# Will this change to a Trainium2 kernel pass its check?

The kernel runs 3 model parts in a row (vitl, musicgen, llama1b) on the 8 cores of one Trainium2 chip. It is written with Tile and Bass and kept as a source tree under src/, which a build step joins into one file. The check builds it, runs it in the instruction-level simulator with the race detector on, and compares the outputs with a reference. The source before the change passes.

## The change

~~~diff
--- a/src/llama1b/config.py
+++ b/src/llama1b/config.py
@@ -4,6 +4,7 @@
 MINE = 24
 SENDERS = 4
 PAIRS = 4
-PIECES = 2
+HT = 8
+CHUNKS = 4
 OUT = 256
 
--- a/src/llama1b/down.py
+++ b/src/llama1b/down.py
@@ -1,26 +1,54 @@
 from src.common import exchange, rank0
-from src.common.dims import P
+from src.common.dims import HALF, P
 from src.common.order import whole
-from src.llama1b.config import L, OUT, PIECES, ROWS, SENDERS
-def run(k):
-    nc, w, (sliced, mm, out) = k.nc, k.stream.w[L + "w_down"], k.s_heads[:3]
-    ps = k.banks.f(6)[:ROWS, :OUT]
-    done = {(sliced, 1): whole(k.rawAll), (mm, 1): whole(*k.hidAll, *w.pieces, k.ident, k.raw), (out, 1): whole(k.lown, k.banks.t[6])}
+from src.llama1b.config import CHUNKS, HT, L, OUT, ROWS
+def shares(k):
+    nc, w, (mm, even, odd) = k.nc, k.stream.w[L + "w_down"], k.s_heads[:3]
+    bank = lambda n: k.banks.f(n)[:ROWS, :]
+    hid = lambda m: k.hid[m // 2][:, m % 2 * ROWS : (m % 2 + 1) * ROWS]
+    done = {(mm, CHUNKS): whole(*k.hid, *w.pieces, k.selected, k.hi)}
+    for n in range(CHUNKS):
+        done[(even if n % 2 == 0 else odd, n // 2 + 1)] = whole(k.lpart[n], k.banks.t[n])
+    def products(n, first, last):
+        for m in range(first, last):
+            one = nc.tensor.matmul(bank(n), hid(m), w.at(m)[:, HALF * n : HALF * (n + 1)], start=False, stop=m == HT - 1)
+        if last == HT:
+            one.then_inc(mm, 1)
     with k.tc.tile_critical(name="llama_down", done=done):
-        nc.gpsimd.tensor_copy(k.raw[:].rearrange("p b (r t) -> p b r t", r=SENDERS), k.rawAll[:, :SENDERS, :].rearrange("p r (b t) -> p b r t", b=2)).then_inc(sliced, 1)
-        nc.tensor.wait_ge(sliced, 1)
-        for b in range(2):
-            nc.tensor.matmul(ps[:, b * P : (b + 1) * P], k.raw[:, b, :], k.ident[:], start=b == 0, stop=False, skip_group_check=True)
-        for g in range(PIECES):
+        for n in range(CHUNKS):
+            nc.tensor.matmul(bank(n), k.selected[:, n % 2, :ROWS], k.hi[:], start=True, stop=False)
+        for n in range(2):
+            products(n, 0, HT - 2)
+        for n in range(CHUNKS):
+            products(n, HT - 2 if n < 2 else 0, HT)
+            out, src = k.lpart[n][:], bank(n).rearrange("p (s f) -> p s f", s=8)
+            if n % 2:
+                nc.scalar.wait_ge(mm, n + 1)
+                nc.scalar.copy(out, src).then_inc(odd, 1)
+            else:
+                nc.vector.wait_ge(mm, n + 1)
+                nc.vector.tensor_copy(out, src).then_inc(even, 1)
+def opened(k):
+    return exchange.opened(k, [t[:] for t in k.lparts])
+def send(k, cc):
+    for n in range(CHUNKS):
+        exchange.scatter(cc, n, k.lparts[n][:], k.lpart[n][:])
+def total(k):
+    nc, (mm, out) = k.nc, k.s_mlp[:2]
+    width = OUT // CHUNKS
+    ps = k.banks.f(4)[:ROWS, :OUT]
+    done = {(mm, 1): whole(*k.lparts, k.ident), (out, 1): whole(k.lown, k.banks.t[4])}
+    with k.tc.tile_critical(name="llama_total", done=done):
+        for n in range(CHUNKS):
             for r in range(8):
-                for i in range(4):
-                    last = (g, r, i) == (PIECES - 1, 7, 3)
-                    one = nc.tensor.matmul(ps, k.hidAll[g][:, r, i * ROWS : (i + 1) * ROWS], w.at(8 * r + 4 * g + i), start=False, stop=last, skip_group_check=True)
+                one = nc.tensor.matmul(ps[:, width * n : width * (n + 1)], k.ident[:ROWS, :ROWS], k.lparts[n][:, r, :], start=r == 0, stop=r == 7)
         one.then_inc(mm, 1)
         nc.vector.wait_ge(mm, 1)
         nc.vector.tensor_copy(k.lown[:], ps).then_inc(out, 1)
 def store(k):
     with exchange.opened(k, [k.lall[:]]) as cc:
         rank0.send(k, cc, [[k.lall[:, r, :]] for r in range(8)], [k.lown[:]])
-    k.nc.sync.dma_start(out=k.outs[2].rearrange("p (r f) -> p r f", r=8), in_=k.lall[:])
+    out = k.outs[2].rearrange("p (n r f) -> p n r f", n=CHUNKS, r=8)
+    for n in range(CHUNKS):
+        k.nc.sync.dma_start(out=out[:, n], in_=k.lall[:, :, OUT // CHUNKS * n : OUT // CHUNKS * (n + 1)])
 
--- a/src/llama1b/gate_up.py
+++ b/src/llama1b/gate_up.py
@@ -1,14 +1,14 @@
-from src.common import exchange, warm
+from src.common import warm
 from src.common.dims import ACT, ALU, KT, P
 from src.common.order import whole
-from src.llama1b.config import L, PAIRS, PIECES, ROWS, SENDERS
+from src.llama1b.config import L, PAIRS, ROWS, SENDERS
 def run(k):
     nc, w, (mm, silu, hid) = k.nc, k.stream.w, k.s_attend[:3]
     weights = w[L + "w_gate"], w[L + "w_up"]
     tokens = lambda kt: k.uAll[:, :SENDERS, kt, :]
     used = [p for x in weights for p in x.pieces[: KT // x.step]]
     pair = lambda g: k.banks.f(4 + g % 2)[:, : 4 * ROWS].rearrange("p (i t) -> p i t", i=4)
-    done = {(mm, PAIRS): whole(k.uAll, *used) + warm.spun(k), (silu, PAIRS): []} | {(hid, 2 * g + 2): whole(k.hid[g]) for g in range(PIECES)}
+    done = {(mm, PAIRS): whole(k.uAll, *used) + warm.spun(k), (silu, PAIRS): []} | {(hid, g + 1): whole(k.hid[g]) for g in range(PAIRS)}
     done[(hid, PAIRS)] += whole(*k.silu, *k.banks.t[4:6])
     with k.tc.tile_critical(name="llama_gate_up", done=done):
         warm.spin(k, 12)
@@ -27,10 +27,5 @@
                 nc.scalar.wait_ge(hid, g - 1)
             nc.scalar.activation(k.silu[g % 2][:], pair(g)[:, 0:2, :], ACT.Silu).then_inc(silu, 1)
             nc.vector.wait_ge(silu, g + 1)
-            nc.vector.tensor_tensor(k.hid[g // 2][:].rearrange("p (i t) -> p i t", i=4)[:, g % 2 * 2 : g % 2 * 2 + 2, :], pair(g)[:, 2:4, :], k.silu[g % 2][:], ALU.mult).then_inc(hid, 1)
-def opened(k):
-    return exchange.opened(k, [t[:] for t in k.hidAll])
-def send(k, cc):
-    for g in range(PIECES):
-        exchange.gather(cc, g, k.hidAll[g][:], k.hid[g][:])
+            nc.vector.tensor_tensor(k.hid[g][:].rearrange("p (i t) -> p i t", i=2), pair(g)[:, 2:4, :], k.silu[g % 2][:], ALU.mult).then_inc(hid, 1)
 
--- a/src/llama1b/plan.py
+++ b/src/llama1b/plan.py
@@ -1,16 +1,15 @@
 from src.common.dims import F32, KT, P
-from src.llama1b.config import MINE, OUT, PIECES, ROWS
+from src.llama1b.config import CHUNKS, MINE, OUT, PAIRS, ROWS
 def place(k):
     ar = k.arena
     k.uOwn = ar.place("uOwn", [P, KT, MINE])
-    k.rawOwn = ar.place("rawOwn", [P, 8, 2 * MINE])
     at = ar.mid
     k.uAll = ar.place("uAll", [P, 8, KT, MINE], offset=at)
-    k.rawAll = ar.place("rawAll", [P, 8, 2 * MINE], offset=at + 3072)
-    k.raw = ar.place("raw", [P, 2, ROWS], offset=at + 3840)
-    k.silu = [ar.place(f"silu{i}", [P, 2, ROWS], F32, offset=at + 4224 + 768 * i) for i in range(2)]
-    k.hid = [ar.place(f"hid{g}", [P, 4 * ROWS], offset=at + 5760 + 768 * g) for g in range(PIECES)]
-    k.hidAll = [ar.place(f"hidAll{g}", [P, 8, 4 * ROWS], offset=ar.big + 6144 * g) for g in range(PIECES)]
+    k.silu = [ar.place(f"silu{i}", [P, 2, ROWS], F32, offset=at + 3072 + 768 * i) for i in range(2)]
+    k.hid = [ar.place(f"hid{g}", [P, 2 * ROWS], offset=at + 4608 + 384 * g) for g in range(PAIRS)]
+    at, width = ar.big, OUT // CHUNKS
+    k.lpart = [ar.place(f"lpart{n}", [ROWS, 8, width], offset=at + 1024 * n) for n in range(CHUNKS)]
+    k.lparts = [ar.place(f"lparts{n}", [ROWS, 8, width], offset=at + 4096 + 1024 * n) for n in range(CHUNKS)]
     k.lown = ar.place("lown", [ROWS, OUT], offset=ar.wide)
     k.lall = ar.place("lall", [ROWS, 8, OUT])
 
--- /dev/null
+++ b/src/llama1b/residual.py
@@ -0,0 +1,19 @@
+from concourse import bass
+from src.common.dims import ALU, P
+from src.common.order import whole
+from src.llama1b.config import MINE
+def place(k):
+    k.selected = k.arena.place("selected", [P, 2, 8 * MINE])
+    k.odd_rows = k.arena.place("odd_rows", [P, 2, MINE], offset=k.arena.mid)
+def build(k, pid):
+    pool, made = k.nc.gpsimd, k.s_rows
+    with k.tc.tile_critical(name="llama_residual", done={(made, 4): whole(k.odd_rows), (made, 6): whole(k.selected)}):
+        pool.memset(k.odd_rows[:], 0.0).then_inc(made, 1)
+        pool.memset(k.selected[:], 0.0).then_inc(made, 1)
+        for c in range(2):
+            pool.wait_ge(made, c + 2)
+            pool.affine_select(k.odd_rows[:, c, :], k.odd_rows[:, c, :], pattern=[[-2, MINE]], channel_multiplier=1, base=-64 * c - 1, compare_op=ALU.not_equal, fill=1.0).then_inc(made, 1)
+        pool.wait_ge(made, 4)
+        for c in range(2):
+            pool.tensor_copy(k.selected[:, c, bass.ds(pid * MINE, MINE)], k.odd_rows[:, c, :]).then_inc(made, 1)
+
--- a/src/llama1b/rows.py
+++ b/src/llama1b/rows.py
@@ -1,14 +1,13 @@
 from src.common import exchange, fold, rownorm, warm
 from src.common.dims import ACT, ALU, HALF, KT, OWN, P, PAD
 from src.common.order import whole
-from src.llama1b.config import MINE
 def run(k):
     nc, v, ready, hi, y = k.nc, k.nc.vector, k.s_fold, k.s_pair[0], k.banks.f(rownorm.Y)
-    st, root, scaled, turn, out, raw = k.s_norm
+    st, root, scaled, turn, out, _ = k.s_norm
     column = lambda i, n=1: k.stats[:, i : i + n]
     done = {(ready, 1): whole(*k.parts, k.lo), (hi, 1): whole(k.hi), (st, 6): whole(k.st6, k.swap), (root, 2): whole(k.eps_rms)}
-    done |= {(scaled, 1): whole(k.stats, k.root, k.banks.t[rownorm.Y]), (turn, 2): whole(k.hn) + warm.spun(k)}
-    done |= {(out, 2): whole(k.uOwn, k.banks.t[2]), (raw, 4): whole(k.rawOwn, k.banks.t[3])}
+    done |= {(scaled, 1): whole(k.stats, k.root, k.banks.t[rownorm.Y]), (turn, 1): whole(k.hn) + warm.spun(k)}
+    done |= {(out, 2): whole(k.uOwn, k.banks.t[2])}
     with k.tc.tile_critical(name="llama_rows", done=done):
         nc.scalar.preload_act_table_set(rownorm.TABLE)
         fold.rows(k, [k.hi, k.lo], None, ready, 10)
@@ -33,24 +32,16 @@
         v.wait_ge(hi, 1)
         v.wait_ge(root, 2)
         v.tensor_scalar(k.hn[:], y, k.root[:], None, ALU.mult).then_inc(scaled, 1)
-        turned = [k.banks.h(2 + i)[:, :HALF].rearrange("p (j r) -> p j r", j=4) for i in range(2)]
-        for i, (rows, sem) in enumerate(((k.hn, scaled), (k.hi, hi))):
-            nc.tensor.wait_ge(sem, 1)
-            for j in range(4):
-                one = nc.tensor.transpose(turned[i][:, j, :], rows[:, j * P : (j + 1) * P], k.ident[:])
-            one.then_inc(turn, 1)
-        odd = lambda i, c: turned[i][:, :, PAD * c + 1 : PAD * c + OWN : 2]
+        turned = k.banks.h(2)[:, :HALF].rearrange("p (j r) -> p j r", j=4)
+        nc.tensor.wait_ge(scaled, 1)
+        for j in range(4):
+            one = nc.tensor.transpose(turned[:, j, :], k.hn[:, j * P : (j + 1) * P], k.ident[:])
+        one.then_inc(turn, 1)
         v.wait_ge(turn, 1)
         for c in range(2):
-            v.tensor_copy(k.uOwn[:, 4 * c : 4 * c + 4, :], odd(0, c)).then_inc(out, 1)
-        v.wait_ge(turn, 2)
-        for c in range(2):
-            for twice in range(2):
-                at = 4 * twice + 2 * c
-                v.tensor_copy(k.rawOwn[:, at : at + 2, :].rearrange("p s (b t) -> p (s b) t", b=2), odd(1, c)).then_inc(raw, 1)
+            v.tensor_copy(k.uOwn[:, 4 * c : 4 * c + 4, :], turned[:, :, PAD * c + 1 : PAD * c + OWN : 2]).then_inc(out, 1)
 def opened(k):
-    return exchange.opened(k, [exchange.flat(k.uAll), k.rawAll[:]])
+    return exchange.opened(k, [exchange.flat(k.uAll)])
 def send(k, cc):
     exchange.gather(cc, 0, exchange.flat(k.uAll), exchange.flat(k.uOwn))
-    exchange.scatter(cc, 1, k.rawAll[:], k.rawOwn[:])
 
--- a/src/main.py
+++ b/src/main.py
@@ -5,9 +5,9 @@
 def input_shard_spec():
     spec = {}
     for name in ("vitl_w_q", "vitl_w_k", "vitl_w_v", "vitl_w_up", "musicgen_w_q", "musicgen_w_k", "musicgen_w_v", "musicgen_w_ck", "musicgen_w_cv",
-                 "musicgen_w_up", "llama1b_w_gate", "llama1b_w_up", "llama1b_w_down"):
+                 "musicgen_w_up", "llama1b_w_gate", "llama1b_w_up"):
         spec[name] = COLS
-    for name in ("vitl_w_down", "musicgen_w_down"):
+    for name in ("vitl_w_down", "musicgen_w_down", "llama1b_w_down"):
         spec[name] = ROWS
     for name in ("vitl_b_q", "vitl_b_k", "vitl_b_v", "vitl_b_up"):
         spec[name] = (EVERYONE,)
--- a/src/schedule.py
+++ b/src/schedule.py
@@ -1,7 +1,7 @@
 from src import weights
 from src.common import affine, consts, heads, mlp, outproj, rownorm, rows_out, selfattn, vectors
 from src.common.stream import Stream
-from src.llama1b import combine, down, gate_up
+from src.llama1b import combine, down, gate_up, residual
 from src.llama1b import plan as llama_plan
 from src.llama1b import rows as llama_rows
 from src.musicgen import blocks as musicgen
@@ -23,6 +23,7 @@
     finish.place(k)
     musicgen_plan.place(k)
     llama_plan.place(k)
+    residual.place(k)
     rows_out.place(k)
     k.stream = Stream(k)
     k.go, k.s_pool = k.sems("stream", "go pool")
@@ -41,7 +42,7 @@
     consts.build(k)
     load(weights.START[:1])
     vectors.load(k, vectors.REST, k.nc.sync, k.s_kept)
-    inputs.rows(k)
+    residual.build(k, inputs.rows(k))
     load(weights.START[1:])
     load(weights.VITL_OUT, (k.go, 2))
     load(weights.VITL_FEED_FORWARD, (k.go, 3))
@@ -82,12 +83,13 @@
         llama_rows.run(k)
         llama_rows.send(k, cc)
     rows_out.keep(k)
-    with gate_up.opened(k) as cc:
-        gate_up.run(k)
-        gate_up.send(k, cc)
     rows_out.send(k, 1)
     rows_out.store(k, 0)
     rows_out.store(k, 1)
-    down.run(k)
+    with down.opened(k) as cc:
+        gate_up.run(k)
+        down.shares(k)
+        down.send(k, cc)
+    down.total(k)
     down.store(k)
 
--- a/src/vitl/inputs.py
+++ b/src/vitl/inputs.py
@@ -23,4 +23,5 @@
         sync.dma_start(out=k.mem[:], in_=k.ins["musicgen_mem"][:, :]).then_inc(mem, 16)
         for i, name in enumerate(("b_o", "b_down")):
             sync.dma_start(out=k.bias_rows[32 * i : 32 * i + 1, :], in_=k.ins[L + name].rearrange("(a f) -> a f", a=1)).then_inc(mem, 16)
+    return pid
 
~~~

## Review

The change moves the llama1b down projection to row-sharded weights with new tiles selected, odd_rows, lpart and lparts. In which order does src/schedule.py place tiles and run the phases?

~~~text
$ cat -n src/schedule.py | sed -n '1,80p'
1	from src import weights
2	from src.common import affine, consts, heads, mlp, outproj, rownorm, rows_out, selfattn, vectors
3	from src.common.stream import Stream
4	from src.llama1b import combine, down, gate_up
5	from src.llama1b import plan as llama_plan
6	from src.llama1b import rows as llama_rows
7	from src.musicgen import blocks as musicgen
8	from src.musicgen import cross
9	from src.musicgen import plan as musicgen_plan
10	from src.musicgen import source
11	from src.vitl import blocks as vitl
12	from src.vitl import finish, inputs, norm_in
13	from src.vitl import plan as vitl_plan
14	def place(k):
15	    k.col, k.cols, k.vec_rows = {}, [], []
16	    vitl_plan.place(k)
17	    rownorm.place(k)
18	    heads.place(k)
19	    selfattn.place(k)
20	    outproj.place(k)
21	    affine.place(k)
22	    mlp.place(k)
23	    finish.place(k)
24	    musicgen_plan.place(k)
25	    llama_plan.place(k)
26	    rows_out.place(k)
27	    k.stream = Stream(k)
28	    k.go, k.s_pool = k.sems("stream", "go pool")
29	def run(k):
30	    place(k)
31	    with k.tc.manual_schedule():
32	        start(k)
33	        vitl_layer(k)
34	        musicgen_layer(k)
35	        llama_layer(k)
36	def start(k):
37	    load = k.stream.load
38	    inputs.positions(k)
39	    load(weights.FIRST)
40	    vectors.load(k, vectors.FIRST, k.nc.scalar, k.stream.sem[7])
41	    consts.build(k)
42	    load(weights.START[:1])
43	    vectors.load(k, vectors.REST, k.nc.sync, k.s_kept)
44	    inputs.rows(k)
45	    load(weights.START[1:])
46	    load(weights.VITL_OUT, (k.go, 2))
47	    load(weights.VITL_FEED_FORWARD, (k.go, 3))
48	    load(weights.VITL_FINISH, (k.go, 4))
49	    norm_in.run(k)
50	    vectors.turn(k, 0, (0, 1))
51	    norm_in.gains(k)
52	def vitl_layer(k):
53	    vitl.attention(k)
54	    vectors.turn(k, 1, (4, 5))
55	    source.run(k)
56	    vitl.feed_forward_gains(k)
57	    vitl.output(k)
58	    vitl.feed_forward(k)
59	    musicgen.head_gains(k)
60	    with vitl.opened_h(k) as cc:
61	        finish.run(k)
62	        vitl.gather_h(k, cc)
63	    rows_out.keep(k)
64	    k.stream.load(weights.MUSICGEN_HEADS, (k.go, 5))
65	def musicgen_layer(k):
66	    musicgen.attention(k)
67	    musicgen.query_gains(k)
68	    k.stream.load(weights.MUSICGEN_OUT, (k.go, 6))
69	    musicgen.output(k)
70	    cross.queries(k)
71	    k.stream.load(weights.MUSICGEN_FEED_FORWARD, (k.go, 7))
72	    cross.attend(k)
73	    musicgen.cross_output(k)
74	    musicgen.feed_forward_gains(k)
75	    tiles = [(name, kt) for name in ("w_gate", "w_up") for kt in range(8)]
76	    combine.run(k, tiles[:11])
77	    musicgen.feed_forward(k)
78	    combine.run(k, tiles[11:])
79	    k.stream.load(weights.LLAMA_ROWS, (k.go, 8))
80	def llama_layer(k):
~~~

Lines 16 to 27 of schedule.py gave the order of place(k); the origin of s_mlp and s_rows was not shown. Hazards: odd_rows at mid declared done at made 4 while its copies count 5 and 6; lparts over older big tiles; pid's engine; semaphore reuse. Which files in src/common place tiles at mid or big?

~~~text
$ grep -rnE 'place\(f?"(\w|\{|\})+", .*offset=|at = ar\.|at = k\.arena' src/common
src/common/selfattn.py:7:    ar, at = k.arena, k.arena.mid
src/common/selfattn.py:8:    k.prob = [ar.place(f"prob{i}", [P, TOK], offset=at + 2304 + 768 * i) for i in range(3)]
src/common/selfattn.py:9:    k.probT = ar.place("probT", [P, 2, TILES, TOK], offset=at + 4608)
src/common/selfattn.py:10:    k.mixT = ar.place("mixT", [P, TOK], offset=at + 9216)
src/common/rows_out.py:6:    k.rows_sent = k.arena.place("rows_sent", [P, HALF], offset=k.arena.wide + 6144)
src/common/stream.py:44:                    t = self.k.arena.place(f"{name}_{i}", [P, step, cols], offset=self.k.arena.ring + self.at)
src/common/mlp.py:9:    k.sig = [ar.place(f"sig{i}", [P, TOK], F32, offset=ar.mid + 1536 * i) for i in range(2)]
src/common/mlp.py:10:    k.hidT = ar.place("hidT", [P, HT, TOK], offset=ar.mid + 3072)
src/common/mlp.py:11:    k.part = [ar.place(f"part{g}", [P, 8, 4 * OWN], offset=ar.big + 3072 * g) for g in range(PIECES)]
src/common/mlp.py:12:    k.parts = [ar.place(f"parts{g}", [P, 8 * 4 * OWN + PAD - OWN], offset=ar.big + 6144 + 3136 * g) for g in range(PIECES)]
src/common/vectors.py:11:    at = k.arena.wide + 4096 + 1536 * i
src/common/vectors.py:12:    halves, rows = k.arena.place(f"halves{i}", [n, HALF], offset=at), k.arena.place(f"rows{i}", [total, P], offset=at + 1024)
src/common/heads.py:6:    ar, at = k.arena, k.arena.mid
src/common/heads.py:7:    k.qT, k.kT = ar.place("qT", [P, TOK], offset=at), ar.place("kT", [P, TOK], offset=at + 768)
src/common/heads.py:8:    k.v = ar.place("v", [P, TILES, P], offset=at + 1536)
~~~

That grep lists the shared offsets in src/common. The change takes pid from inputs.rows into a pool copy. On which engine does inputs.py make pid, and what do the pool and sync engines already have ahead of residual.build in inputs.rows?

~~~text
$ cat -n src/vitl/inputs.py | sed -n '1,25p'
1	from concourse import bass
2	from src.common import rownorm
3	from src.common.dims import HALF, OWN, P, PAD
4	from src.common.order import whole
5	from src.vitl.config import L
6	def positions(k):
7	    came = k.stream.sem[4:7]
8	    with k.tc.tile_critical(name="vitl_x", done={(s, 16): whole(k.xs[t]) for t, s in enumerate(came)}):
9	        for t in range(3):
10	            k.nc.sync.dma_start(out=k.xs[t][:], in_=k.ins[L + "x"][t * P : (t + 1) * P, :]).then_inc(came[t], 16)
11	        k.nc.scalar.preload_act_table_set(rownorm.TABLE)
12	def rows(k):
13	    pool, sync, clear, came, mem = k.nc.gpsimd, k.nc.sync, k.s_pair[0], k.s_pool, k.s_rows
14	    pid = pool.partition_id()
15	    done = {(clear, 2): whole(k.mixR), (came, 32): whole(k.own), (mem, 48): whole(k.bias_rows, k.mem)}
16	    with k.tc.tile_critical(name="vitl_inputs", done=done):
17	        pool.memset(k.own[:], 0.0).then_inc(clear, 1)
18	        pool.memset(k.mixR[:, 8 * OWN :], 0.0).then_inc(clear, 1)
19	        pool.wait_ge(clear, 2)
20	        for c in range(2):
21	            own = k.ins[L + "x"][bass.ds(pid * OWN, OWN), HALF * c : HALF * (c + 1)]
22	            pool.dma_start(out=k.own[PAD * c : PAD * c + OWN, :], in_=own).then_inc(came, 16)
23	        sync.dma_start(out=k.mem[:], in_=k.ins["musicgen_mem"][:, :]).then_inc(mem, 16)
24	        for i, name in enumerate(("b_o", "b_down")):
25	            sync.dma_start(out=k.bias_rows[32 * i : 32 * i + 1, :], in_=k.ins[L + name].rearrange("(a f) -> a f", a=1)).then_inc(mem, 16)
~~~

pid is made on pool at inputs.py line 14. The names s_rows, s_mlp, s_heads and s_attend and the pool counts are still open. Where does src/ define and use each semaphore group, and does s_rows exist in the source before the change?

~~~text
$ grep -rnE 's_rows|s_mlp|s_heads|s_attend|sems\(|s_pool' src
src/vitl/norm_in.py:10:    nc, xs, (st, root, norm, turn) = k.nc, k.xs, k.s_mlp[:4]
src/vitl/norm_in.py:38:    nc, (even, odd) = k.nc, k.s_mlp[4:6]
src/vitl/inputs.py:13:    pool, sync, clear, came, mem = k.nc.gpsimd, k.nc.sync, k.s_pair[0], k.s_pool, k.s_rows
src/vitl/inputs.py:15:    done = {(clear, 2): whole(k.mixR), (came, 32): whole(k.own), (mem, 48): whole(k.bias_rows, k.mem)}
src/vitl/inputs.py:25:            sync.dma_start(out=k.bias_rows[32 * i : 32 * i + 1, :], in_=k.ins[L + name].rearrange("(a f) -> a f", a=1)).then_inc(mem, 16)
src/vitl/plan.py:8:    k.bias_rows = ar.place("bias_rows", [33, D])
src/vitl/finish.py:4:    (k.s_fold,) = k.sems("fold", "rows")
src/vitl/finish.py:6:    done = {(k.s_fold, 1): whole(*k.parts, k.bias_rows, k.ones, k.lo)}
src/vitl/finish.py:10:        fold.rows(k, [k.hi, k.lo], k.bias_rows[32:33, :], k.s_fold, 6)
src/vitl/blocks.py:28:        outproj.run(k, L + "out", k.stream.w[L + "w_o"], mix_lhs(k), [k.mixR, k.own, k.bias_rows], [k.own], k.bias_rows[0:1, :], (5, 14), True, ACT.Sigmoid)
src/musicgen/cross.py:7:    nc, w, (clear, mm, out) = k.nc, k.stream.w[L + "w_cq"], k.s_mlp[:3]
src/musicgen/cross.py:25:    nc, (score, low, exp, total, norm, turn, even, odd, mixed, out) = k.nc, k.s_attend
src/musicgen/source.py:8:    turned, copied, mm, out = k.s_mlp[:4]
src/schedule.py:28:    k.go, k.s_pool = k.sems("stream", "go pool")
src/common/selfattn.py:12:    k.s_attend = k.sems("attend", "score low exp total norm turn even odd mix out")
src/common/selfattn.py:15:    score, low, exp, total, norm, turn, even, odd, mixed, out = k.s_attend
src/common/rows_out.py:5:    (k.s_kept,) = k.sems("rows_out", "kept")
src/common/stream.py:28:        self.sem = k.sems("stream", " ".join(f"s{i}" for i in range(SLOTS)))
src/common/mlp.py:14:    k.s_mlp = k.sems("mlp", "up sig hid down even odd clear")
src/common/mlp.py:20:    nc, banks, (up, sig, hid, down, even, odd, clear) = k.nc, k.banks, k.s_mlp
src/common/outproj.py:5:    (k.s_rows,) = k.sems("outproj", "rows")
src/common/outproj.py:7:    nc, rows, y = k.nc, k.s_rows, k.banks.f(rownorm.Y)
src/common/affine.py:6:    k.s_affine = k.sems("affine", "mm scaled made")
src/common/context.py:7:    def sems(self, prefix, names):
src/common/heads.py:9:    k.s_heads = k.sems("heads", "mm q k v")
src/common/heads.py:11:    nc, w, (mm, q, kk, v) = k.nc, k.stream.w, k.s_heads
src/common/rownorm.py:13:    k.s_norm = k.sems("norm", "st root left turn out raw")
src/common/rownorm.py:14:    k.s_pair = k.sems("pair", "hi lo")
src/llama1b/down.py:6:    nc, w, (sliced, mm, out) = k.nc, k.stream.w[L + "w_down"], k.s_heads[:3]
src/llama1b/combine.py:6:    nc, (scaled, added) = k.nc, k.s_heads[2:]
src/llama1b/gate_up.py:6:    nc, w, (mm, silu, hid) = k.nc, k.stream.w, k.s_attend[:3]
~~~

s_rows exists, from outproj.py line 5, and residual would reuse it after inputs.rows' three sync DMAs to count 48. Pool-side work before residual was shown only inside inputs.rows. Where do the docs define tile_critical?

~~~text
$ grep -rnE 'tile_critical|manual_schedule' docs
(library or docs, not printed)
~~~

The docs grep pointed to docs/trainium-docs/programming-models/02-tile.md on critical sections. How does the section with done order later accesses of overlapping bytes, and what must each listed count cover?

~~~text
$ cat -n docs/trainium-docs/programming-models/02-tile.md | sed -n '112,180p'
(library or docs, not printed)
~~~

02-tile.md says of sections with done= that the kernel has to list true values, at which the tiles are finished; that Tile has later code wait for a tile's listed value where that code depends on what the body does with the tile; that at the edges of a body it treats two aliases (tensors that alloc_sbuf_tensor_at put on common bytes, each under its own name, and for which the kernel builds no SBTensorHandle of its own) as it would one tensor touched on overlapping bytes; and that an increment of a listed semaphore, unless it comes from another core, is held back until the previous section on that semaphore has reached its whole count. odd_rows is listed at made 4 while the copies still read it. In heads.py, qT shares odd_rows' first bytes at mid: which engine writes qT, and after which waits?

~~~text
$ cat -n src/common/heads.py | sed -n '1,34p'
1	from src.common.dims import ACT, ALU, KT, P, TOK
2	from src.common import warm
3	from src.common.order import whole
4	TILES = TOK // P
5	def place(k):
6	    ar, at = k.arena, k.arena.mid
7	    k.qT, k.kT = ar.place("qT", [P, TOK], offset=at), ar.place("kT", [P, TOK], offset=at + 768)
8	    k.v = ar.place("v", [P, TILES, P], offset=at + 1536)
9	    k.s_heads = k.sems("heads", "mm q k v")
10	def project(k, layer, rhs, lhs, reads, bias, spins=0, go=False):
11	    nc, w, (mm, q, kk, v) = k.nc, k.stream.w, k.s_heads
12	    banks = [k.banks.f(i)[:, :TOK] for i in range(3)]
13	    names = [layer + n for n in ("w_q", "w_k", "w_v")]
14	    done = {(mm, 3): whole(*reads, *(p for n in names for p in w[n].pieces)) + (warm.spun(k) if spins else [])}
15	    done |= {(s, 1): whole(t, k.banks.t[i]) for i, (s, t) in enumerate(((q, k.qT), (kk, k.kT), (v, k.v)))}
16	    with k.tc.tile_critical(name=layer + "qkv", done=done):
17	        warm.spin(k, spins)
18	        for kt in range(KT):
19	            for i in range(2):
20	                one = nc.tensor.matmul(banks[i], w[names[i]].at(kt), rhs(kt), start=kt == 0, stop=kt == KT - 1)
21	                if kt == KT - 1:
22	                    one.then_inc(mm, 1)
23	                elif go and kt == i == 0:
24	                    one.then_inc(k.go, 1)
25	        for t in range(TILES):
26	            for kt in range(KT):
27	                one = nc.tensor.matmul(banks[2][:, t * P : (t + 1) * P], lhs(kt, t), w[names[2]].at(kt), start=kt == 0, stop=kt == KT - 1)
28	        one.then_inc(mm, 1)
29	        nc.vector.wait_ge(mm, 1)
30	        nc.vector.tensor_scalar(k.qT[:], banks[0], bias[0], 0.125, ALU.add, ALU.mult).then_inc(q, 1)
31	        nc.scalar.wait_ge(mm, 2)
32	        nc.scalar.activation(k.kT[:], banks[1], ACT.Identity, bias=bias[1]).then_inc(kk, 1)
33	        nc.scalar.wait_ge(mm, 3)
34	        nc.scalar.copy(k.v[:].rearrange("p t c -> p (t c)"), banks[2]).then_inc(v, 1)
~~~

heads.py line 30 writes qT on vector; the one wait written for vector before it in this section is mm 1, and Tile may add others. Whether any pool work sits between residual.build and qT depends on the first attention. What does norm_in.py do before it, on which engines, and does any of its waits or increments lie behind pool's copies of odd_rows?

~~~text
$ cat -n src/vitl/norm_in.py | sed -n '1,49p'
1	from src.common.dims import ACT, ALU, D, HALF, KT, P, TOK
2	from src.common import rownorm, warm
3	from src.common.order import whole
4	from src.common.vectors import vec
5	from src.vitl.config import L
6	TILES = TOK // P
7	def spot(k, kt):
8	    return k.banks.h(3 + kt // 2)[:, kt % 2 * TOK : (kt % 2 + 1) * TOK]
9	def run(k):
10	    nc, xs, (st, root, norm, turn) = k.nc, k.xs, k.s_mlp[:4]
11	    done = {(st, 9): whole(k.vst6), (root, 6): whole(k.vst2, k.eps), (norm, 3): whole(k.vroot)}
12	    done |= {(turn, n + 1): whole(k.banks.t[3 + n], *(xs if n == 3 else [])) for n in range(4)}
13	    done[(turn, 4)] += warm.spun(k)
14	    with k.tc.tile_critical(name="vitl_norm_in", done=done):
15	        warm.spin(k, 12)
16	        for t in range(TILES + 1):
17	            if t < TILES:
18	                for c in range(2):
19	                    nc.vector.bn_stats(k.vst6[:, t, c, :], xs[t][:, c * HALF : (c + 1) * HALF]).then_inc(st, 1)
20	                nc.vector.wait_ge(st, 3 * t + 2)
21	                nc.vector.bn_aggr(k.vst2[:, t, :], k.vst6[:, t]).then_inc(st, 1)
22	                nc.scalar.wait_ge(st, 3 * t + 3)
23	                rownorm.inverse_root(k, k.vroot[:, t : t + 1], k.vst2[:, t, 1:2], root, 2 * t)
24	            if t:
25	                nc.vector.wait_ge(root, 2 * t)
26	                nc.vector.tensor_scalar(xs[t - 1][:], xs[t - 1][:], k.vst2[:, t - 1, 0:1], k.vroot[:, t - 1 : t], ALU.subtract, ALU.mult).then_inc(norm, 1)
27	                nc.tensor.wait_ge(norm, t)
28	                for kt in range(KT):
29	                    columns = xs[t - 1][:, HALF * (kt // 4) + kt % 4 : HALF * (kt // 4 + 1) : 4]
30	                    mm = nc.tensor.transpose(spot(k, kt)[:, (t - 1) * P : t * P], columns, k.ident[:])
31	                    if t == TILES and kt % 2:
32	                        mm.then_inc(turn, 1)
33	                    if t == 1 and kt == 0:
34	                        mm.then_inc(k.go, 1)
35	                if t < TILES:
36	                    warm.spin(k, 5)
37	def gains(k):
38	    nc, (even, odd) = k.nc, k.s_mlp[4:6]
39	    done = {(even, n + 1): whole(k.hT[4 * (n // 2) + n % 2], k.banks.t[3 + n // 2 * 2]) for n in range(4)}
40	    done |= {(odd, n + 1): whole(k.hT[4 * (n // 2) + 2 + n % 2], k.banks.t[4 + n // 2 * 2]) for n in range(4)}
41	    done[(even, 4)] += whole(k.cols[0])
42	    done[(odd, 4)] += whole(k.cols[0])
43	    with k.tc.tile_critical(name="vitl_gains", done=done):
44	        for kt in range(KT):
45	            gain, bias = vec(k, L + "g_a", kt), vec(k, L + "b_a", kt)
46	            if kt // 2 % 2:
47	                nc.scalar.activation(k.hT[kt][:], spot(k, kt), ACT.Identity, bias=bias, scale=gain).then_inc(odd, 1)
48	            else:
49	                nc.vector.tensor_scalar(k.hT[kt][:], spot(k, kt), gain, bias, ALU.mult, ALU.add).then_inc(even, 1)
~~~

norm_in.py holds no pool instruction. What does vitl/blocks.py run in attention, output and feed_forward, and does a collective opening or a pool instruction come ahead of the first write of qT?

~~~text
$ cat -n src/vitl/blocks.py | sed -n '1,35p'
1	from src.common import affine, exchange, heads, mlp, outproj, selfattn
2	from src.common.dims import ACT, OWN, P, PAD
3	from src.common.vectors import vec
4	from src.vitl.config import L
5	def hT_all(k):
6	    return lambda kt: k.hAll[:, :, kt, :]
7	def mixes(k):
8	    return k.mixR[:, : 8 * OWN].rearrange("p (r t) -> p r t", r=8)
9	def mix_lhs(k):
10	    return lambda kt: k.mixR[:, kt * OWN : kt * OWN + PAD]
11	def gather_h(k, cc):
12	    exchange.gather(cc, 0, exchange.flat(k.hAll), exchange.flat(k.hOwn))
13	def scatter_mix(k, cc):
14	    exchange.scatter(cc, 0, mixes(k), k.mixT[:].rearrange("p (s t) -> p s t", s=8))
15	def scatter_parts(k, cc):
16	    for g in range(mlp.PIECES):
17	        exchange.scatter(cc, g, mlp.messages(k, g), k.part[g][:])
18	def opened_h(k):
19	    return exchange.opened(k, [exchange.flat(k.hAll)])
20	def attention(k):
21	    lhs = lambda kt, t: k.hT[kt][:, t * P : (t + 1) * P]
22	    with exchange.opened(k, [mixes(k)]) as cc:
23	        heads.project(k, L, lambda kt: k.hT[kt][:], lhs, [*k.hT, k.cols[0]], (vec(k, L + "b_q"), vec(k, L + "b_k")))
24	        selfattn.attend(k, L, False, vec(k, L + "b_v"), k.cols[:1])
25	        scatter_mix(k, cc)
26	def output(k):
27	    with opened_h(k) as cc:
28	        outproj.run(k, L + "out", k.stream.w[L + "w_o"], mix_lhs(k), [k.mixR, k.own, k.bias_rows], [k.own], k.bias_rows[0:1, :], (5, 14), True, ACT.Sigmoid)
29	        gather_h(k, cc)
30	def feed_forward_gains(k):
31	    affine.fold(k, [L + "w_up"], (L + "g_m", L + "b_m"), k.hid_bias[0], vec(k, L + "b_up", 0, mlp.HT), (k.hid_bias[1], 1.702))
32	def feed_forward(k):
33	    with exchange.opened(k, [mlp.messages(k, g) for g in range(mlp.PIECES)]) as cc:
34	        mlp.run(k, L, hT_all(k), [k.hAll], True, 3)
35	        scatter_parts(k, cc)
~~~

blocks.py line 22 opens an exchange first. odd_rows' copies may be unordered with qT unless the opening, or a wait not yet read, orders them. What do exchange.opened, gather and scatter call, and is a wait of vector on pool written there, between residual.build's copies and the vector write of qT?

~~~text
$ cat -n src/common/exchange.py | sed -n '1,12p'
1	from src.common.dims import CORES
2	GROUP = [list(range(CORES))]
3	def opened(k, outs, stream=None):
4	    return k.tc.collective(replica_groups=GROUP, shared_outs=outs, sems=len(outs), stream=stream)
5	def gather(cc, i, every, mine, pattern="R p f -> S p R f"):
6	    inc = cc.remote_dma_broadcast_einops(every, mine, remote_sem=cc.sems[i], repeat=pattern)
7	    cc.wait_inc(cc.sems[i], inc, acquire=[every])
8	def scatter(cc, i, got, mine, pattern="R p S f -> S p R f"):
9	    inc = cc.remote_dma_broadcast_einops(got, mine, remote_sem=cc.sems[i], rearrange=pattern)
10	    cc.wait_inc(cc.sems[i], inc, acquire=[got])
11	def flat(t):
12	    return t[:].rearrange("p r k t -> p r (k t)") if len(t.shape) == 4 else t[:].rearrange("p k t -> p (k t)")
~~~

exchange.py lines 3 to 10 call collective, remote broadcasts and wait_inc, lines 11 and 12 reshape a tile, and no wait of vector on pool is written there. Which lines of vectors.py load, turn and copy the vec rows, and on which engines, ahead of qT?

~~~text
$ grep -rnE 'nc\.(vector|scalar|tensor|sync|any)|tile_critical|def |done' src/common/vectors.py
8:def load(k, group, queue, came):
18:    with k.tc.tile_critical(name="vectors", done={(came, 16 * (len(norms) + len(others))): whole(halves, rows)}):
27:def turn(k, i, banks):
33:    done = {(turned, 1): whole(halves, rows, k.ident), (copied, 2 * len(outs)): whole(*outs, *(k.banks.t[b] for b in banks))}
34:    with k.tc.tile_critical(name="vectors_turn", done=done):
36:            nc.tensor.transpose(ps[:, j, :], halves[:, j::4], k.ident[:n, :n])
37:        nc.tensor.transpose(other, rows[:], k.ident[:total, :total]).then_inc(turned, 1)
38:        nc.vector.wait_ge(turned, 1)
40:            nc.vector.tensor_copy(out[:, : 4 * n].rearrange("p (v j) -> p j v", j=4), ps).then_inc(copied, 1)
41:            nc.vector.tensor_copy(out[:, 4 * n :], other).then_inc(copied, 1)
42:def vec(k, name, i=0, n=1, cols=None):
~~~

In vectors.py, turn uses tensor and vector; load takes its queue as an argument, which schedule.py lines 40 and 43 give as scalar and sync. outproj.py line 5 owns s_rows. Does outproj.py reuse s_rows with increments only after heads and selfattn, so that it cannot order the qT write behind pool's copies?

~~~text
$ cat -n src/common/outproj.py | sed -n '1,22p'
1	from src.common import rownorm, warm
2	from src.common.dims import HALF, KT, PAD
3	from src.common.order import whole
4	def place(k):
5	    (k.s_rows,) = k.sems("outproj", "rows")
6	def run(k, name, w, lhs, reads, terms, bias, spins, go, table=None):
7	    nc, rows, y = k.nc, k.s_rows, k.banks.f(rownorm.Y)
8	    done = {(rows, 1): whole(*w.pieces, *reads, *([k.ones] if bias is not None else []))}
9	    done |= rownorm.norm_done(k) | rownorm.pair_done(k)
10	    with k.tc.tile_critical(name=name, done=done):
11	        rownorm.seed(k, terms, bias)
12	        warm.spin(k, spins[0])
13	        for kt in range(KT):
14	            for c in range(2):
15	                one = nc.tensor.matmul(y[PAD * c : PAD * (c + 1), :], lhs(kt), w.at(kt)[:, HALF * c : HALF * (c + 1)], start=False, stop=kt == KT - 1)
16	                if go and c == kt == 0:
17	                    one.then_inc(k.go, 1)
18	        one.then_inc(rows, 1)
19	        rownorm.norm(k, rows, spins[1])
20	        if table is not None:
21	            nc.scalar.preload_act_table(table)
22	        rownorm.pair(k)
~~~

outproj.py line 18 answers that s_rows is next used by a tensor increment in outproj.run, which vitl/blocks.py line 28 calls in output; schedule.py runs attention, with heads, at line 53 and output at line 57. Does the check report the pool copies of odd_rows against the vector write of qT?

## Verdict

1. The change adds residual.build: pool fills odd_rows at arena mid (two memsets and two affine_selects bring made to 4), then two copies read odd_rows into selected (made 5 and 6). done lists odd_rows at 4, although it is read until 6.
2. qT also lies at mid (heads.py line 7), 768 bytes against odd_rows' 96 (2 x 24 x 2). Before the change, no odd_rows existed there.
3. By the rule of 02-tile.md on listed tiles and such aliases, vector's qT write (heads.py line 30) waits for made 4 plus the entry count 48. Its mm wait leads to tensor, hT and xs; norm_in.py and vectors.py show no pool work. The exchange in blocks.py line 22 shows no wait of vector on pool. Nothing read orders the copies before qT. This weighs most: a write after an unordered read, likely reported.
4. s_rows: the 48 DMA counts come first, since by 02-tile.md pool's own increments of it are held back until that section's count is full; the next user, outproj.py line 18, is later. pid is made on pool.
5. Still open: lparts over older big tiles through the opening, hi's pad rows, rank0.py's queues, and the detector's exact two-engine rule; each weighs less.

Forecast: data race.

## The check

~~~text
tile_stack_vitl_musicgen_llama1b.py: 39 modules, 1243 lines
E   concourse.bass_interp.WorkerRaceCondition: Worker process crashed during simulation: 1 (exit code 1), 2 (exit code 1), 3 (exit code 1), 4 (exit code 1), 5 (exit code 1), 6 (exit code 1), 7 (exit code 1), 8 (exit code 1)
E   Worker 1 raised bass_rust.RaceCondition: Single-core race (core 0)
E   WRITE(timed_kernel/qT_120) without proper synchronization with prior op READ(timed_kernel/odd_rows_171) which is Pool instruction #23, but this WRITE is only synchronized with Pool instructions through #22.
E   Prior Instruction I-293 :  PL TensorCopy out=[dt.bfloat16@timed_kernel/selected_170_set:R[Pool_tmp_6110][[384, 128], [1, 24]]] in=[dt.bfloat16@timed_kernel/odd_rows_171_set:[[48, 128], [1, 24]]]  update:S[outproj_rows]++1 layer=timed_kernel
E   Current Instruction I-533 : DVE TensorScalarPtr wait:S[outproj_rows]>=52 out=[dt.bfloat16@timed_kernel/qT_120_set:[[384, 128], [1, 384]]] in=[dt.float32@bank0_set:[[512, 128], [1, 384]], dt.float32@timed_kernel/cols0_197_set+16:[[19, 128], [1, 1]], 0.125] op0=AluOpType.add reverse0=False op1=AluOpType.mult reverse1=False apply_transpose=False is_tensor_scalar_addr=False is_scalar_tensor_tensor=False is_tensor_tensor_scan=False negate_second_output=False  update:S[heads_q]++1 layer=timed_kernel
E   Prior READ AP: PhysicalAccessPattern(ap=[[48, 128], [1, 24]], offset=0, dtype=dt.bfloat16, dynamic_ap_info=None, memref='timed_kernel/odd_rows_171', memsetref='timed_kernel/odd_rows_171_set', shape_register=None, bass_ap=None)
E   Current WRITE AP: PhysicalAccessPattern(ap=[[384, 128], [1, 384]], offset=0, dtype=dt.bfloat16, dynamic_ap_info=None, memref='timed_kernel/qT_120', memsetref='timed_kernel/qT_120_set', shape_register=None, bass_ap=None)
E   Shadow view of prior READ:200
E   Shadow view of current WRITE:227
E   Prior Instruction Traceback:
E     File "test_sim_stack_vitl_musicgen_llama1b.py", line 1161, in test_tile_stack_vitl_musicgen_llama1b
E       _rtest()
E     File "test_sim_stack_vitl_musicgen_llama1b.py", line 867, in test_tile_stack_vitl_musicgen_llama1b
E       _ret = tile_stack_vitl_musicgen_llama1b_kernel(tc, ins, outs)
E     File "src/main.py:16, in tile_stack_vitl_musicgen_llama1b_kernel
E       schedule__run(common_context__Kernel(tc, ins, outs))
E     File "src/schedule.py:33, in schedule__run
E       schedule__start(k)
E     File "src/schedule.py:45, in schedule__start
E       llama1b_residual__build(k, vitl_inputs__rows(k))
E     File "src/llama1b/residual.py:18, in llama1b_residual__build
E       pool.tensor_copy(k.selected[:, c, llama1b_residual__bass.ds(pid * llama1b_config__MINE, llama1b_config__MINE)], k.odd_rows[:, c, :]).then_inc(made, 1)
E   Current Instruction Traceback:
E     File "test_sim_stack_vitl_musicgen_llama1b.py", line 1161, in test_tile_stack_vitl_musicgen_llama1b
E       _rtest()
E     File "test_sim_stack_vitl_musicgen_llama1b.py", line 867, in test_tile_stack_vitl_musicgen_llama1b
E       _ret = tile_stack_vitl_musicgen_llama1b_kernel(tc, ins, outs)
E     File "src/main.py:16, in tile_stack_vitl_musicgen_llama1b_kernel
E       schedule__run(common_context__Kernel(tc, ins, outs))
E     File "src/schedule.py:34, in schedule__run
E       schedule__vitl_layer(k)
E     File "src/schedule.py:54, in schedule__vitl_layer
E       vitl_blocks__attention(k)
E     File "src/vitl/blocks.py:23, in vitl_blocks__attention
E       common_heads__project(k, vitl_config__L, lambda kt: k.hT[kt][:], lhs, [*k.hT, k.cols[0]], (common_vectors__vec(k, vitl_config__L + "b_q"), common_vectors__vec(k, vitl_config__L + "b_k")))
E     File "src/common/heads.py:30, in common_heads__project
E       nc.vector.tensor_scalar(k.qT[:], banks[0], bias[0], 0.125, common_dims__ALU.add, common_dims__ALU.mult).then_inc(q, 1)
E   caused by RuntimeError: in instruction I-533: OpDebugInfo(OpDebugInfoData { op_name: None, tensorizer_id: None, filename: Some("tile_stack_vitl_musicgen_llama1b.py"), lineno: Some(361), bass_funcname: Some("common_heads__project"), kernel_name: Some("test_tile_stack_vitl_musicgen_llama1b:timed_kernel"), 
E   (The other workers' errors are in this exception's `raised`, and on stderr.)
1 failed
~~~

## Finding the cause

The race detector answered the last question: on core 0 qT's vector write waits for outproj_rows 52, while pool's copy of odd_rows into selected, which increments past that count, is unordered with it. Which line of residual.py declares odd_rows finished, and how many increments does its body make in total?

~~~text
$ cat -n src/llama1b/residual.py | sed -n '1,19p'
1	from concourse import bass
2	from src.common.dims import ALU, P
3	from src.common.order import whole
4	from src.llama1b.config import MINE
5	def place(k):
6	    k.selected = k.arena.place("selected", [P, 2, 8 * MINE])
7	    k.odd_rows = k.arena.place("odd_rows", [P, 2, MINE], offset=k.arena.mid)
8	def build(k, pid):
9	    pool, made = k.nc.gpsimd, k.s_rows
10	    with k.tc.tile_critical(name="llama_residual", done={(made, 4): whole(k.odd_rows), (made, 6): whole(k.selected)}):
11	        pool.memset(k.odd_rows[:], 0.0).then_inc(made, 1)
12	        pool.memset(k.selected[:], 0.0).then_inc(made, 1)
13	        for c in range(2):
14	            pool.wait_ge(made, c + 2)
15	            pool.affine_select(k.odd_rows[:, c, :], k.odd_rows[:, c, :], pattern=[[-2, MINE]], channel_multiplier=1, base=-64 * c - 1, compare_op=ALU.not_equal, fill=1.0).then_inc(made, 1)
16	        pool.wait_ge(made, 4)
17	        for c in range(2):
18	            pool.tensor_copy(k.selected[:, c, bass.ds(pid * MINE, MINE)], k.odd_rows[:, c, :]).then_inc(made, 1)
~~~

residual.py line 10 answers the question: odd_rows is declared finished at made 4, while lines 11, 12, 15 and 18 make six increments and line 18 still reads odd_rows at counts 5 and 6. Does the check pass once both tiles are listed at made 6?

The race detector names pool's TensorCopy of odd_rows into selected (residual.py line 18) as a read, and vector's write of qT (heads.py line 30) as a later write without proper order. qT and odd_rows share the bytes at arena mid. The change's residual.py line 10 lists odd_rows at made 4, the count after two memsets and two affine_selects. The two copies then read odd_rows and raise made to 5 and 6. The semaphore outproj_rows had 48 from inputs.py at entry, so Tile gave the qT write the wait 48 + 4 = 52, which is met before either copy has finished. The true last count for odd_rows is 6.

~~~diff
--- a/src/llama1b/residual.py
+++ b/src/llama1b/residual.py
@@ -7,7 +7,7 @@
     k.odd_rows = k.arena.place("odd_rows", [P, 2, MINE], offset=k.arena.mid)
 def build(k, pid):
     pool, made = k.nc.gpsimd, k.s_rows
-    with k.tc.tile_critical(name="llama_residual", done={(made, 4): whole(k.odd_rows), (made, 6): whole(k.selected)}):
+    with k.tc.tile_critical(name="llama_residual", done={(made, 6): whole(k.odd_rows, k.selected)}):
         pool.memset(k.odd_rows[:], 0.0).then_inc(made, 1)
         pool.memset(k.selected[:], 0.0).then_inc(made, 1)
         for c in range(2):
~~~

With both tiles listed at made 6, the qT write will likely wait for outproj_rows 54, after both copies, and this race should go away. The check will likely pass; a later fault in down.py or in the opening over the big tiles, not reached by the first run, remains possible.

~~~text
tile_stack_vitl_musicgen_llama1b.py: 39 modules, 1243 lines
Relative error of output 0 in the simulator: 3.785e-03
Relative error of output 1 in the simulator: 5.756e-03
Relative error of output 2 in the simulator: 6.960e-03
1 passed
~~~

## Why

In src/llama1b/residual.py, line 10 listed odd_rows as finished at made 4, but the two pool copies on line 18 still read it while raising made to 5 and 6. qT lies on the same bytes at arena mid. The semaphore, outproj_rows, stood at 48 on entry from src/vitl/inputs.py, so the vector write of qT in src/common/heads.py, line 30, waited for 52, short of both copies' counts. The first run raised RaceCondition for that write against a copy's read. The second run differed in line 10 alone, with odd_rows and selected both listed at made 6, and it passed; that isolates the listed count as the cause.

In these runs, listing odd_rows at the count reached before its last reads left qT's write unordered with a copy, and listing it at the count those reads reach held.

Read before the verdict: src/schedule.py:1-80, src/vitl/inputs.py:1-25, docs/trainium-docs/programming-models/02-tile.md:112-180, src/common/heads.py:1-34, src/vitl/norm_in.py:1-49, src/vitl/blocks.py:1-35, src/common/exchange.py:1-12, src/common/outproj.py:1-22.
